# Will this change to a Trainium2 kernel pass its check?

The kernel runs 3 model parts in a row (tinyllama, hgrn, minicpm2) on the 8 cores of one Trainium2 chip. It is written with Tile and Bass and kept as a source tree under src/, which a build step joins into one file. The check builds it, runs it in the instruction-level simulator with the race detector on, and compares the outputs with a reference. The source before the change passes.

## The change

~~~diff
--- a/src/common/consts.py
+++ b/src/common/consts.py
@@ -9,7 +9,7 @@
         self.eye32, self.eye = tile("const", "eye32", [128, 128], F32), tile("const", "eye", [128, 128])
         self.mask32, self.mask = tile("const", "mask32", [128, 128], F32), tile("const", "mask", [128, 128])
         self.own = tile("const", "own", [72, 24], F32)
-        self.minus_half = tile("const", "minus_half", [128, 1], F32)
+        self.minus_half, self.half = (tile("const", n, [128, 1], F32) for n in ("minus_half", "half"))
     def load(self, dst, table):
         nc, sem = self.cx.nc, self.cx.tc.alloc_semaphore(dst.name.split("/")[-1] + "_in")
         src = nc.inline_tensor(table.astype(np.float32), name=dst.name.split("/")[-1] + "_table")
@@ -18,6 +18,7 @@
     def identity(self):
         cx, nc = self.cx, self.cx.nc
         here = self.load(self.eye32, np.eye(128))
+        cx.dve.tick(nc.vector.memset(self.half[:], 0.5))
         self.half_ready = cx.dve.tick(nc.vector.memset(self.minus_half[:], -0.5))
         cx.hold(nc.vector, here)
         self.ready = cx.dve.tick(nc.vector.tensor_copy(self.eye[:], self.eye32[:]))
--- a/src/common/rows.py
+++ b/src/common/rows.py
@@ -11,6 +11,6 @@
     return out
 def join_halves(cx, every, col, n, *after):
     v = every.rearrange("p (c h) f -> p c h f", h=2)
-    cx.hold(cx.nc.vector, *after)
-    return cx.dve.tick(cx.nc.vector.tensor_copy(v[64:128, :, 0, col : col + n], v[0:64, :, 1, col : col + n]))
+    cx.hold_pool(*after)
+    return cx.pool.tick(cx.nc.gpsimd.tensor_copy(v[64:128, :, 0, col : col + n], v[0:64, :, 1, col : col + n]))
 
--- a/src/hgrn/gates.py
+++ b/src/hgrn/gates.py
@@ -54,15 +54,16 @@
     s.gated = m
     cx.hold(nc.scalar, m, s.b_f)
     th = cx.act.tick(nc.scalar.activation(soft[:, 0, :], gate[:, 2, :], ACT.Tanh, bias=p.b_f[0:rows, h : h + 1], scale=0.5))
+    cx.hold(nc.scalar, th)
+    keep = cx.act.tick(nc.scalar.activation(soft[:, 1, :], soft[:, 0, :], ACT.Identity, bias=cx.consts.half[0:rows], scale=0.5))
     side = cx.act.tick(nc.scalar.activation(gate[:, 0, :], gate[:, 0, :], ACT.Silu))
     cx.hold(nc.vector, th)
-    keep = tick(nc.vector.tensor_scalar(soft[:, 1, :], soft[:, 0, :], 0.5, 0.5, ALU.mult, ALU.add))
     lose = tick(nc.vector.tensor_scalar(soft[:, 2, :], soft[:, 0, :], -0.5, 0.5, ALU.mult, ALU.add))
     cx.hold(nc.vector, lose)
     feed = tick(nc.vector.scalar_tensor_tensor(gate[:, 1, :], gate[:, 1, :], s.vectors.col("h_b_u", 2)[0:rows, h : h + 1], soft[:, 2, :], ALU.add, ALU.mult))
     trail, last = p.trail[i % 2][0:rows, h, :], p.trail[(i - 1) % 2][0:rows, h, T - 1 : T]
-    cx.hold(nc.vector, feed, s.trailed[h], *(s.trail_free if i == 0 else ()))
+    cx.hold(nc.vector, feed, keep, s.trailed[h], *(s.trail_free if i == 0 else ()))
     s.trailed[h] = tick(nc.vector.tensor_tensor_scan(trail, soft[:, 1, :], gate[:, 1, :], last if i else 0.0, ALU.mult, ALU.add))
-    cx.hold(nc.vector, s.trailed[h], side)
-    s.done[h] = s.gate_free[h] = tick(nc.vector.tensor_tensor(p.sm[i][0:rows, T * h : T * h + T], trail, gate[:, 0, :], ALU.mult))
+    cx.hold_pool(s.trailed[h], side)
+    s.done[h] = s.gate_free[h] = cx.pool.tick(nc.gpsimd.tensor_tensor(p.sm[i][0:rows, T * h : T * h + T], trail, gate[:, 0, :], ALU.mult))
 
~~~

## Review

The change moves join_halves and the last product of the gates to the pool engine and moves keep to the scalar engine. Only the diff has been printed so far. What does src/hgrn/gates.py hold before the change, and which waits, counters and tiles surround the moved instructions?

~~~text
$ cat -n src/hgrn/gates.py | sed -n '1,75p'
1	from src.common.norm import gathered_root, row
2	from src.common.pipes import chain
3	from src.common.types import ACT, ALU
4	from src.common.rows import join_halves
5	from src.hgrn.config import D, HALF, OWN, T, operand
6	def join_columns(cx, s):
7	    w, here = cx.stream.get("yuf")
8	    half, room = cx.stream.get("yu_half")
9	    for j in range(2):
10	        cx.hold_pool(here, *room)
11	        s.half = cx.pool.tick(cx.nc.gpsimd.tensor_copy(half[:, :, HALF * j : HALF * j + HALF], w[:, :, OWN * j + 128 : OWN * j + OWN]))
12	def gates(cx, s, i):
13	    nc, p = cx.nc, s.p
14	    w, here = cx.stream.get("yuf")
15	    half, _ = cx.stream.get("yu_half")
16	    x, arrived = p.y0T[i], s.y0T[i]
17	    cols = p.cols[:, 3 * (i % 2) : 3 * (i % 2) + 3]
18	    joined = join_halves(cx, x[:], T, T, arrived)
19	    r = gathered_root(cx, cols, x[:], 8, D, 128, arrived)
20	    (a, free_a), (b, free_b) = cx.arena.wide.take(), cx.arena.wide.take()
21	    tiles = operand(x)
22	    marks = []
23	    for j in range(5):
24	        out = a.f[:, T * j : T * j + T] if j < 3 else b.f[0 : (128, HALF)[j - 3], T * (j - 3) : T * (j - 2)]
25	        c = OWN * j if j < 3 else 2 * OWN + 128
26	        block = (lambda k: half[:, k, :]) if j == 3 else (lambda k: w[:, k, c : c + (128 if j < 3 else HALF)])
27	        inst = chain(cx, out, [(block(k), tiles[k]) for k in range(12)], {0: [s.half if j == 3 else here, arrived, *(free_a if j < 3 else free_b)], 8: [joined]})
28	        marks.append(cx.pe.tick(inst))
29	        if j == 1:
30	            line = row(cx, p.row[i][:], cols[:, 2:3], r)
31	        if j == 2:
32	            _recur(cx, s, i, 0, a.f[:, 0:384].rearrange("p (j t) -> p j t", t=T), None, line, marks[2])
33	            cx.arena.wide.give(a, s.gated)
34	        if j < 4:
35	            yield
36	    if i == 2:
37	        cx.stream.free("yuf", marks[4])
38	        cx.stream.free("yu_half", marks[4])
39	    f = b.f
40	    _recur(cx, s, i, 1, f[0:64, 0:T], (f[64:128, 0:T], f[0:64, T : 2 * T]), line, marks[4])
41	    cx.arena.wide.give(b, s.gated)
42	    s.s[i] = s.done[0], s.done[1]
43	def _recur(cx, s, i, h, y, uf, line, mark):
44	    nc, p, rows = cx.nc, s.p, (128, 64)[h]
45	    gate, soft, tick = p.gate[h], p.soft[h], cx.dve.tick
46	    r = p.row[i][:]
47	    cx.hold(nc.vector, mark, line, s.gate_free[h])
48	    if uf is None:
49	        m = tick(nc.vector.tensor_tensor(gate[:], y, r.unsqueeze(1).to_broadcast([128, 3, T]), ALU.mult))
50	    else:
51	        tick(nc.vector.tensor_tensor(gate[:, 0, :], y, r[0:64], ALU.mult))
52	        tick(nc.vector.tensor_tensor(gate[:, 1, :], uf[0], r[64:128], ALU.mult))
53	        m = tick(nc.vector.tensor_tensor(gate[:, 2, :], uf[1], r[0:64], ALU.mult))
54	    s.gated = m
55	    cx.hold(nc.scalar, m, s.b_f)
56	    th = cx.act.tick(nc.scalar.activation(soft[:, 0, :], gate[:, 2, :], ACT.Tanh, bias=p.b_f[0:rows, h : h + 1], scale=0.5))
57	    side = cx.act.tick(nc.scalar.activation(gate[:, 0, :], gate[:, 0, :], ACT.Silu))
58	    cx.hold(nc.vector, th)
59	    keep = tick(nc.vector.tensor_scalar(soft[:, 1, :], soft[:, 0, :], 0.5, 0.5, ALU.mult, ALU.add))
60	    lose = tick(nc.vector.tensor_scalar(soft[:, 2, :], soft[:, 0, :], -0.5, 0.5, ALU.mult, ALU.add))
61	    cx.hold(nc.vector, lose)
62	    feed = tick(nc.vector.scalar_tensor_tensor(gate[:, 1, :], gate[:, 1, :], s.vectors.col("h_b_u", 2)[0:rows, h : h + 1], soft[:, 2, :], ALU.add, ALU.mult))
63	    trail, last = p.trail[i % 2][0:rows, h, :], p.trail[(i - 1) % 2][0:rows, h, T - 1 : T]
64	    cx.hold(nc.vector, feed, s.trailed[h], *(s.trail_free if i == 0 else ()))
65	    s.trailed[h] = tick(nc.vector.tensor_tensor_scan(trail, soft[:, 1, :], gate[:, 1, :], last if i else 0.0, ALU.mult, ALU.add))
66	    cx.hold(nc.vector, s.trailed[h], side)
67	    s.done[h] = s.gate_free[h] = tick(nc.vector.tensor_tensor(p.sm[i][0:rows, T * h : T * h + T], trail, gate[:, 0, :], ALU.mult))
~~~

The change calls hold_pool and cx.pool, whose definitions have not been printed yet. Where over the whole of src/ are hold_pool, the pool counter, gpsimd, join_halves, gate_free and done set and used?

~~~text
$ grep -rnE 'hold_pool|\.pool\b|gpsimd|join_halves|gate_free|\.done\b' src
src/minicpm2/project.py:4:from src.common.rows import join_halves
src/minicpm2/project.py:13:    joined = join_halves(cx, x[:], N, N, s.xall)
src/minicpm2/project.py:33:    cx.hold_pool(s.hidden_free)
src/minicpm2/project.py:34:    s.q_clear = cx.pool.tick(cx.nc.gpsimd.memset(s.p.q[:], 0.0))
src/minicpm2/weights.py:25:        nc.gpsimd.dma_start(out=p.cs[:, j, :], in_=ins[n].rearrange("o e -> (o e)").partition_broadcast(N)).then_inc(sem, 16)
src/minicpm2/ffn.py:4:from src.common.rows import join_halves
src/minicpm2/ffn.py:12:    joined = join_halves(cx, x[:], N, N, s.x1all)
src/minicpm2/entry.py:14:        cx.hold_pool(*s.early_free)
src/minicpm2/entry.py:15:        clear = cx.pool.tick(nc.gpsimd.memset(x[:], 0.0))
src/schedule.py:34:    t.vectors = h.vectors = m.vectors = Vectors(cx, "late", names, pieces, cx.nc.gpsimd)
src/schedule.py:35:    t.own = Vectors(cx, "own_g", ["g", "g+"], t_weights.own_pieces(cx, ti), cx.nc.gpsimd)
src/schedule.py:51:    h.y0all, h.y0T, h.y0, h.trailed, h.done, h.gate_free = t.y0all, t.y0T, t.y0, [None, None], [None, None], [None, None]
src/common/norm.py:10:    cx.hold_pool(m, cx.consts.ready)
src/common/norm.py:11:    return cx.pool.tick(nc.gpsimd.tensor_tensor(out, mean, cx.consts.minus_half[0:n], ALU.pow))
src/common/rows.py:12:def join_halves(cx, every, col, n, *after):
src/common/vectors.py:10:        self.cleared = self.cx.pool.tick(self.cx.nc.gpsimd.memset(self.stage[:], 0.0))
src/common/exchange.py:12:        cx, pool = self.cx, self.cx.nc.gpsimd
src/common/exchange.py:26:        self.cx.hold(self.cx.nc.gpsimd, self.opened, *self.ends(""))
src/common/context.py:11:        self.pe, self.act, self.dve, self.pool = self.counters = [Progress(self, n) for n in ("pe", "act", "dve", "pool")]
src/common/context.py:30:    def hold_pool(self, *marks):
src/common/context.py:31:        self.hold(self.nc.gpsimd, self.pool.now(), *marks)
src/tinyllama/weights.py:40:    pool, sem = cx.nc.gpsimd, cx.tc.alloc_semaphore("xown_in")
src/tinyllama/weights.py:41:    x, pid = cx.inputs("tinyllama")["x"].rearrange("(i p) n -> p i n", p=T), cx.pid(cx.nc.gpsimd)
src/tinyllama/ffn_in.py:9:        cx.hold_pool(here, *room)
src/tinyllama/ffn_in.py:10:        s.half = cx.pool.tick(cx.nc.gpsimd.tensor_copy(half[:, :, HALF * j : HALF * j + HALF], w[:, :, 128 * WHOLE : FF]))
src/hgrn/gates.py:4:from src.common.rows import join_halves
src/hgrn/gates.py:10:        cx.hold_pool(here, *room)
src/hgrn/gates.py:11:        s.half = cx.pool.tick(cx.nc.gpsimd.tensor_copy(half[:, :, HALF * j : HALF * j + HALF], w[:, :, OWN * j + 128 : OWN * j + OWN]))
src/hgrn/gates.py:18:    joined = join_halves(cx, x[:], T, T, arrived)
src/hgrn/gates.py:42:    s.s[i] = s.done[0], s.done[1]
src/hgrn/gates.py:47:    cx.hold(nc.vector, mark, line, s.gate_free[h])
src/hgrn/gates.py:67:    s.done[h] = s.gate_free[h] = tick(nc.vector.tensor_tensor(p.sm[i][0:rows, T * h : T * h + T], trail, gate[:, 0, :], ALU.mult))
src/hgrn/output.py:15:    cx.hold_pool(s.y0[i], p.b_o_in, *s.flow_free)
src/hgrn/output.py:16:    res = cx.pool.tick(nc.gpsimd.tensor_tensor(p.res[:, i, :], p.y0[i][:, 0:OWN], p.b_o[:], ALU.add))
src/hgrn/output.py:19:            cx.hold_pool(*s.msg_free)
src/hgrn/output.py:20:            s.x1m_clear = cx.pool.tick(nc.gpsimd.memset(p.x1m[t][64:128, T : 2 * T], 0.0))
src/hgrn/weights.py:20:    cx.nc.gpsimd.dma_start(out=p.b_o[:], in_=cx.inputs("hgrn")["b_o"][:].partition_broadcast(128)).then_inc(sem, 16)
src/hgrn/ffn_in.py:4:from src.common.rows import join_halves
src/hgrn/ffn_in.py:10:    joined = join_halves(cx, x[:], T, T, arrived)
~~~

The lines show that join_halves is called in minicpm2/project.py, minicpm2/ffn.py, hgrn/gates.py and hgrn/ffn_in.py, and that hold_pool in context.py waits on pool.now() plus the given marks. How do Progress, hold and tick count and wait?

~~~text
$ cat -n src/common/context.py | sed -n '1,70p'
1	from contextlib import ExitStack, contextmanager
2	from src.common.arena import Arena
3	from src.common.exchange import Exchange
4	from src.common.order import Holds, Progress
5	class Context:
6	    def __init__(self, tc, ins, outs):
7	        self.tc, self.nc, self.ins, self.outs = tc, tc.nc, ins, outs
8	        self.stack = ExitStack()
9	        self.arena = Arena(tc.nc, self.stack)
10	        self.section, self.hold = None, Holds(self)
11	        self.pe, self.act, self.dve, self.pool = self.counters = [Progress(self, n) for n in ("pe", "act", "dve", "pool")]
12	        self.exchange = Exchange(self)
13	        self.pids = {}
14	        self.stream = self.consts = self.squared = None
15	    def pid(self, engine):
16	        if engine.engine not in self.pids:
17	            self.pids[engine.engine] = engine.partition_id()
18	        return self.pids[engine.engine]
19	    def progress(self):
20	        return [c.now() for c in self.counters]
21	    @contextmanager
22	    def critical(self, name):
23	        self.section, self.arena.touched, done = name, {}, {}
24	        for c in self.counters:
25	            c.count = 0
26	        with self.tc.tile_critical(name=name, done=done):
27	            yield
28	            for m in filter(None, self.progress()):
29	                done[m.sem, m.value] = [x.tensor[:] for x in self.arena.touched.values()]
30	    def hold_pool(self, *marks):
31	        self.hold(self.nc.gpsimd, self.pool.now(), *marks)
32	    def inputs(self, layer):
33	        return {k[len(layer) + 1 :]: v for k, v in self.ins.items() if k.startswith(layer + "_")}
~~~

The lines show that each critical section resets counters. How do Progress and Holds in order.py choose semaphores and waits, and is the wait on the same engine dropped?

~~~text
$ cat -n src/common/order.py | sed -n '1,75p'
1	from collections import namedtuple
2	Mark = namedtuple("Mark", "sem value section", defaults=(None,))
3	class Progress:
4	    def __init__(self, cx, name):
5	        self.cx, self.sem, self.count = cx, cx.tc.alloc_semaphore(name), 0
6	    def tick(self, inst):
7	        inst.then_inc(self.sem, 1)
8	        self.count += 1
9	        return self.now()
10	    def now(self):
11	        return Mark(self.sem, self.count, self.cx.section) if self.count else None
12	class Holds:
13	    def __init__(self, cx):
14	        self.cx, self.passed = cx, {}
15	    def __call__(self, engine, *marks):
16	        for m in marks:
17	            if m is None or m.section not in (None, self.cx.section):
18	                continue
19	            key = engine.engine, m.sem.name, m.section
20	            if self.passed.get(key, 0) < m.value:
21	                engine.wait_ge(m.sem, m.value)
22	                self.passed[key] = m.value
23	def run(*stages):
24	    for s in stages:
25	        for _ in s:
26	            pass
27	def step(*stages):
28	    for s in stages:
29	        next(s, None)
30	def pause(gaps):
31	    for _ in range(gaps):
32	        yield
33	def weave(main, *others):
34	    left = list(others)
35	    for _ in main:
36	        while left:
37	            if next(left[0], left) is left:
38	                left.pop(0)
39	                continue
40	            break
41	    run(*left)
~~~

The grep showed that schedule.py hands trailed, done and gate_free to the hgrn state at line 51. In what order are gates, output and the feed-forward parts of hgrn built, and which sends stand between them?

~~~text
$ cat -n src/schedule.py | sed -n '80,159p'
80	    t.vectors.turn()
81	    t.own.turn()
82	    step(attends[2], attends[2])
83	    run(outputs[1])
84	    step(x1s[0])
85	    weave(attends[2], x1s[0])
86	    run(outputs[2])
87	    step(x1s[1])
88	    t_in.join_columns(cx, t)
89	    weave(ins[0], x1s[1], pause(5), x1s[2])
90	    run(ins[1])
91	    h_weights.forget_bias(cx, h)
92	    m_weights.shape_rotary(cx, m.p)
93	    run(ins[2])
94	    run(outs[0], outs[1])
95	    weave(outs[2], pause(2), t.ends[0])
96	    run(t.ends[1])
97	def recurrence(cx, t, h):
98	    three = range(3)
99	    h.glu_done, h.trail_free = t.glu_done, [t.down[2]]
100	    h_gates.join_columns(cx, h)
101	    gates, h.x1s = ([f(cx, h, i) for i in three] for f in (h_gates.gates, h_output.finish))
102	    part = cx.exchange.ends("part")
103	    run(gates[0])
104	    step(t.ends[2])
105	    weave(gates[1], t.ends[2])
106	    h.msg_free, h.flow_free = cx.exchange.ends("y0"), [t.y0[2]]
107	    run(h_output.output(cx, h, 0, 0, *part))
108	    run(gates[2])
109	    run(h_output.output(cx, h, 1, 1, *part))
110	    step(h.x1s[0])
111	    weave(h_output.output(cx, h, 2, 0, *cx.exchange.ends("s0")), h.x1s[0])
112	    run(h.x1s[1])
113	def recurrence_feed_forward(cx, h):
114	    ins = [h_in.ffn_in(cx, h, i) for i in range(3)]
115	    weave(ins[0], pause(4), h.x1s[2])
116	    h_out.send_y0(cx, h, 0)
117	    run(h_out.ffn_out(cx, h, 0, 1, *cx.exchange.ends("s1")))
118	    run(ins[1])
119	    h_out.send_y0(cx, h, 1)
120	    run(h_out.ffn_out(cx, h, 1, 0, *cx.exchange.ends("s2")))
121	    h_out.finish(cx, h, 0)
122	    h_out.send_y0(cx, h, 2)
123	    run(ins[2])
124	    h_out.send_y1(cx, h, 0)
125	    run(h_out.ffn_out(cx, h, 2, 1, *cx.exchange.ends("half0")))
126	    cx.stream.free("h_wd", cx.pe.now())
127	def decode_attention(cx, h, m):
128	    keys = m_cache.turn_keys(cx, m)
129	    for _ in range(5):
130	        step(keys)
131	    h_out.finish(cx, h, 1)
132	    h_out.finish(cx, h, 2)
133	    m.y1, m.early_free, m.hidden_free = h.y1[2], [h.x1[2]], cx.pe.now()
134	    m_entry.entry(cx, m)
135	    m.seen["x"] = m.xall
136	    m_project.clear_queries(cx, m)
137	    run(keys)
138	    m_warm.warm_up(cx, m, 6)
139	    h_out.send_y1(cx, h, 1)
140	    h_out.send_y1(cx, h, 2)
141	    m_project.project(cx, m)
142	    m_warm.warm_up(cx, m, 4)
143	    m_scores.scores(cx, m)
144	    m_warm.warm_up(cx, m, 10)
145	    m_values.values(cx, m)
146	    m_warm.warm_up(cx, m, 16)
147	    arrived(cx, [*h.p.y0all, *h.p.y1all], [*h.y0all.values(), *h.y1all.values(), m.mixall])
148	def decode_feed_forward(cx, m):
149	    m_output.output(cx, m)
150	    m_warm.warm_up(cx, m, 14)
151	    m_ffn.ffn_in(cx, m)
152	    m_warm.warm_up(cx, m, 12)
153	    m_ffn.ffn_out(cx, m)
154	    cx.exchange.finish()
155	    arrived(cx, [m.p.y2all], [m.y2all])
156	def arrived(cx, tiles, marks):
157	    sp = cx.nc.sync
158	    cx.hold(sp, *marks)
159	    sp.clobber_nop([sp.lower_ap(t[:]) for t in tiles])
~~~

The grep showed hgrn/output.py holding the pool engine for res and x1m, beside the moved product that writes p.sm. Who reads p.sm and the marks in s.s, and what does the pool engine wait for there?

~~~text
$ cat -n src/hgrn/output.py | sed -n '1,60p'
1	from src.common.norm import squares
2	from src.common.pipes import turn_out
3	from src.common.reduce import add_parts, groups_of, send_partial
4	from src.common.types import ALU, F32
5	from src.hgrn.config import HALF, OWN, T
6	def output(cx, s, i, slot, *free):
7	    p = s.p
8	    w, here = cx.stream.get("wo2")
9	    lhs = [p.sm[i][:, 0:T], p.sm[i][0:HALF, T : 2 * T]]
10	    s.mixed[i] = yield from send_partial(cx, f"s{i}", p.stage[slot], p.mixed[i], groups_of(OWN), lhs, [w[:, 0, :], w[0:HALF, 1, :]], here, *s.s[i], *free)
11	    if i == 2:
12	        cx.stream.free("wo2", cx.pe.now())
13	def finish(cx, s, i):
14	    nc, p = cx.nc, s.p
15	    cx.hold_pool(s.y0[i], p.b_o_in, *s.flow_free)
16	    res = cx.pool.tick(nc.gpsimd.tensor_tensor(p.res[:, i, :], p.y0[i][:, 0:OWN], p.b_o[:], ALU.add))
17	    if i == 0:
18	        for t in range(3):
19	            cx.hold_pool(*s.msg_free)
20	            s.x1m_clear = cx.pool.tick(nc.gpsimd.memset(p.x1m[t][64:128, T : 2 * T], 0.0))
21	    bank, m = add_parts(cx, p.mixed[i], slice(0, T), s.mixed[i])
22	    xb = p.xb[i % 2]
23	    cx.hold(nc.vector, m, res, s.x1_turned.get(i - 2))
24	    b = cx.dve.tick(nc.vector.tensor_tensor(xb[:], bank.f[:, 0:OWN], p.res[:, i, :], ALU.add))
25	    s.x1[i] = cx.dve.tick(nc.vector.tensor_tensor(p.x1[:, i, :], bank.f[:, 0:OWN], p.res[:, i, :], ALU.add))
26	    cx.arena.wide.give(bank, s.x1[i])
27	    yield
28	    cx.hold(nc.scalar, *s.msg_free)
29	    end = turn_out(cx, xb, OWN, p.x1m[i], s.vectors.col("h_g_m", 2), b)
30	    s.x1_turned[i] = cx.pe.now()
31	    stat = squares(cx, p.junk[:, 0:OWN], p.x1[:, i, :], p.x1m[i][:].bitcast(F32)[:, 128:129], s.x1[i])
32	    s.x1all[i] = cx.exchange.gather(f"x1_2{i}", p.x1all[i][:], p.x1m[i][:], end, stat, s.x1m_clear)
~~~

The lines show that Holds drops marks of other sections and waits already passed by the same engine. Moving join_halves moves its hold on arrived from vector to pool. Does hgrn/ffn_in.py give arrived to its later readers, and does PE wait on joined?

~~~text
$ cat -n src/hgrn/ffn_in.py | sed -n '1,50p'
1	from src.common.glu import glu_columns
2	from src.common.norm import gathered_root, row
3	from src.common.pipes import chain
4	from src.common.rows import join_halves
5	from src.hgrn.config import BLOCKS, D, T, operand
6	def ffn_in(cx, s, i):
7	    nc, p = cx.nc, s.p
8	    w, here = cx.stream.get("h_wgu")
9	    x, arrived = p.x1all[i], s.x1all[i]
10	    joined = join_halves(cx, x[:], T, T, arrived)
11	    cols = p.cols[:, 6 + 3 * (i % 2) : 9 + 3 * (i % 2)]
12	    r = gathered_root(cx, cols, x[:], 8, D, 128, arrived)
13	    tiles = operand(x)
14	    g, u = cx.arena.wide.take(), cx.arena.wide.take()
15	    for b in range(2 * BLOCKS):
16	        (bank, free), at = (g, u)[b // BLOCKS], b % BLOCKS
17	        inst = chain(cx, bank.f[:, T * at : T * at + T], [(w[:, k, 128 * b : 128 * b + 128], tiles[k]) for k in range(12)], {0: [*free, here, arrived], 8: [joined]})
18	        m = cx.pe.tick(inst)
19	        if b == 1:
20	            line = row(cx, p.row[i][:], cols[:, 2:3], r)
21	        if b < 2 * BLOCKS - 1:
22	            yield
23	    if i == 2:
24	        cx.stream.free("h_wgu", m)
25	    blocks = lambda v: v.rearrange("p (b t) -> p b t", t=T)
26	    read, s.glu_done = glu_columns(cx, p.glu, blocks(p.hid[i][:]), blocks(g[0].f), blocks(u[0].f), p.row[i][:], BLOCKS, 128, m, line, s.glu_done)
27	    cx.arena.wide.give(g[0], read)
28	    cx.arena.wide.give(u[0], read)
29	    s.hid[i] = s.glu_done
~~~

The grep put a join_halves on s.xall at line 13 of minicpm2/project.py. Which vector readers of that tile follow, and is s.xall handed to them by their own holds once the copy leaves the vector engine?

~~~text
$ cat -n src/minicpm2/project.py | sed -n '1,60p'
1	from src.common.norm import gathered_root
2	from src.common.pipes import chain, turn
3	from src.common.rope import rotate
4	from src.common.rows import join_halves
5	from src.common.types import ACT, ALU
6	from src.minicpm2.config import D, E, GROUPS, N, QKV, SCORE_SCALE
7	def operand(every):
8	    return [every[:, k, 0:N] for k in range(8)] + [every[:, 2 * k, N : 2 * N] for k in range(4)]
9	def project(cx, s):
10	    nc, p = cx.nc, s.p
11	    w, here = cx.stream.get("wqkv3")
12	    x = p.xall[0]
13	    joined = join_halves(cx, x[:], N, N, s.xall)
14	    r = gathered_root(cx, p.cols[0:N, 0:3], x[:], 8, D, N, s.xall)
15	    scale = p.cols[0:N, 2:3]
16	    bank, free = cx.arena.wide.take()
17	    m = cx.pe.tick(chain(cx, bank.f[0:N, 0:QKV], [(t, w[:, k, :]) for k, t in enumerate(operand(x))], {0: [*free, here, s.xall], 8: [joined]}))
18	    heads = bank.f[0:N, 0 : (GROUPS + 1) * E].rearrange("p (h e) -> p h e", e=E)
19	    read, end = rotate(cx, [p.rot[:, :, c, :] for c in range(2)], heads, p.cos[:], p.sin[:], scale, p.first[:], p.second[:], m, r, p.ready, s.hidden_free)
20	    cx.hold(nc.scalar, read)
21	    s.v = cx.act.tick(nc.scalar.activation(p.v[:], bank.f[0:N, (GROUPS + 1) * E : QKV], ACT.Copy, scale=scale))
22	    cx.arena.wide.give(bank, s.v)
23	    bank, m = turn(cx, [(lambda h, a=a: h[:, N * a : N * a + N], p.rot[:, a].rearrange("p c e -> p (c e)")) for a in range(GROUPS + 1)], end)
24	    cx.hold(nc.vector, m, s.q_clear)
25	    for c in range(2):
26	        half = slice(64 * c, 64 * c + 64)
27	        src = bank.h[half, 0 : (GROUPS + 1) * N].rearrange("p (a i c) -> p i a c", a=GROUPS + 1, c=2)[:, :, :, c]
28	        dst = p.q[half].rearrange("p (i s) -> p i s", s=78)[:, :, GROUPS * c : GROUPS * c + GROUPS]
29	        cx.dve.tick(nc.vector.tensor_scalar(dst, src[:, :, 0:GROUPS], SCORE_SCALE, None, ALU.mult))
30	        s.operands = cx.dve.tick(nc.vector.tensor_copy(p.k[half], src[:, :, GROUPS]))
31	    cx.arena.small.give(bank, s.operands)
32	def clear_queries(cx, s):
33	    cx.hold_pool(s.hidden_free)
34	    s.q_clear = cx.pool.tick(cx.nc.gpsimd.memset(s.p.q[:], 0.0))
~~~

The grep put a join_halves on s.x1all at line 12 of minicpm2/ffn.py. Which readers of that tile follow there, and is s.x1all handed to them by their own holds once the copy leaves the vector engine?

~~~text
$ cat -n src/minicpm2/ffn.py | sed -n '1,60p'
1	from src.common.glu import glu_rows
2	from src.common.norm import gathered_root
3	from src.common.pipes import chain, turn
4	from src.common.rows import join_halves
5	from src.common.types import ACT, ALU
6	from src.minicpm2.config import D, FF, FF_BLOCKS, FF_ROWS, N, OWN, RESIDUAL_SCALE
7	from src.minicpm2.project import operand
8	def ffn_in(cx, s):
9	    nc, p = cx.nc, s.p
10	    w, here = cx.stream.get("wgu3")
11	    x = p.xall[1]
12	    joined = join_halves(cx, x[:], N, N, s.x1all)
13	    r = gathered_root(cx, p.cols[0:N, 0:3], x[:], 8, D, N, s.x1all)
14	    banks = []
15	    for h in range(2):
16	        bank, free = cx.arena.wide.take()
17	        m = cx.pe.tick(chain(cx, bank.f[0:N, 0:FF], [(t, w[:, k, FF * h : FF * h + FF]) for k, t in enumerate(operand(x))], {0: [*free, here, s.x1all], 8: [joined]}))
18	        banks.append(bank)
19	    cx.stream.free("wgu3", m)
20	    g, u = (b.f[0:N, 0:FF] for b in banks)
21	    read, end = glu_rows(cx, p.hid[:], g, u, p.cols[0:N, 2:3], p.silu[:], m, r)
22	    for b in banks:
23	        cx.arena.wide.give(b, read, end)
24	    bank, m = turn(cx, [(lambda h, j=j: h[0:FF_ROWS, N * j : N * j + N], p.hid[:, j:FF:FF_BLOCKS]) for j in range(FF_BLOCKS)], end)
25	    cx.hold(nc.scalar, m)
26	    end = cx.act.tick(nc.scalar.activation(p.hT[:], bank.h[0:FF_ROWS, 0 : FF_BLOCKS * N], ACT.Copy))
27	    cx.arena.small.give(bank, end)
28	    s.hall = cx.exchange.gather("hid3", p.hall[:], p.hT[:], end)
29	def ffn_out(cx, s):
30	    nc, p = cx.nc, s.p
31	    w, here = cx.stream.get("wd3")
32	    bank, free = cx.arena.wide.take()
33	    m = cx.pe.tick(chain(cx, bank.f[0:N, 0:OWN], [(p.hall[:, k // FF_BLOCKS, N * (k % FF_BLOCKS) : N * (k % FF_BLOCKS) + N], w[:, k, :]) for k in range(8 * FF_BLOCKS)], {0: [*free, here, s.hall]}))
34	    cx.stream.free("wd3", m)
35	    cx.stream.free("wqkv3", m)
36	    cx.hold(nc.vector, m, s.x1)
37	    end = cx.dve.tick(nc.vector.scalar_tensor_tensor(p.y2[:], bank.f[0:N, 0:OWN], RESIDUAL_SCALE, p.x1[:], ALU.mult, ALU.add))
38	    cx.arena.wide.give(bank, end)
39	    s.y2all = cx.exchange.gather("y2", p.y2all[:], p.y2[:], end)
~~~

The grep put a pool power in common/norm.py, and the callers import gathered_root from there, the two in hgrn also row. Which engine reads the gathered tile there, with which holds, and how does row use its marks?

~~~text
$ cat -n src/common/norm.py | sed -n '1,45p'
1	from src.common.types import ACT, ALU, AX, EPS, F32
2	def squares(cx, junk, x, out, *after):
3	    cx.hold(cx.nc.scalar, cx.squared, *after)
4	    cx.squared = cx.act.tick(cx.nc.scalar.activation(junk, x, ACT.Square, accum_out=out))
5	    return cx.squared
6	def inverse_root(cx, out, mean, ss, width, *after):
7	    nc, n = cx.nc, out.shape[0]
8	    cx.hold(nc.vector, *after)
9	    m = cx.dve.tick(nc.vector.tensor_scalar(mean, ss, 1.0 / width, EPS, ALU.mult, ALU.add))
10	    cx.hold_pool(m, cx.consts.ready)
11	    return cx.pool.tick(nc.gpsimd.tensor_tensor(out, mean, cx.consts.minus_half[0:n], ALU.pow))
12	def gathered_root(cx, cols, every, slots, width, n, *after):
13	    nc = cx.nc
14	    pitch = every.shape[2] // 2
15	    parts = every[0:n].rearrange("p c f -> p (c f)").bitcast(F32).rearrange("p (c f) -> p f c", f=pitch)[:, pitch - 1, 0:slots]
16	    cx.hold(nc.vector, *after)
17	    m = cx.dve.tick(nc.vector.tensor_reduce(cols[:, 0:1], parts, AX.X, ALU.add))
18	    return inverse_root(cx, cols[:, 2:3], cols[:, 1:2], cols[:, 0:1], width, m)
19	def row(cx, out, scale, *after):
20	    nc = cx.nc
21	    bank, free = cx.arena.small.take()
22	    cx.hold(nc.tensor, *free, cx.consts.ready, *after)
23	    m = cx.pe.tick(nc.tensor.matmul(bank.f[:, 0:128], scale.to_broadcast([128, 128]), cx.consts.eye32[:], start=True, stop=True))
24	    cx.hold(nc.scalar, m)
25	    end = cx.act.tick(nc.scalar.activation(out, bank.f[:, 0:128], ACT.Copy))
26	    cx.arena.small.give(bank, end)
27	    return end
~~~

The lines of hgrn/output.py pass the marks s.s[i] to send_partial in common/reduce.py, and these marks now come from the pool counter. Which engine holds them there before it reads p.sm?

~~~text
$ cat -n src/common/reduce.py | sed -n '1,60p'
1	from src.common.types import ACT
2	def groups_of(own, rest=0):
3	    out = [(slice(2 * own * j, 2 * own * (j + 1)), lambda t, j=j: t[:, 2 * j : 2 * j + 2, 0:own], own) for j in range(4)]
4	    if rest:
5	        out.append((slice(8 * own, 8 * (own + rest)), lambda t: t[:, :, own : own + rest], rest))
6	    return out
7	def send_partial(cx, name, stage, every, groups, lhs, weights, *after):
8	    nc, pe, ends = cx.nc, cx.nc.tensor, []
9	    for j, (cols, part, shape) in enumerate(groups):
10	        bank, free = cx.arena.wide.take()
11	        cx.hold(pe, *free, *after)
12	        width = cols.stop - cols.start
13	        for k, (lhsT, w) in enumerate(zip(lhs, weights)):
14	            inst = pe.matmul(bank.f[:, 0:width], lhsT, w[:, cols], start=k == 0, stop=k == len(lhs) - 1)
15	        m = cx.pe.tick(inst)
16	        src = bank.f[:, 0:width].rearrange("p (c n) -> p c n", n=shape)
17	        if j % 2:
18	            cx.hold(nc.vector, m, *after)
19	            end = cx.dve.tick(nc.vector.tensor_copy(part(stage), src))
20	        else:
21	            cx.hold(nc.scalar, m, *after)
22	            end = cx.act.tick(nc.scalar.activation(part(stage), src, ACT.Copy))
23	        cx.arena.wide.give(bank, end)
24	        ends.append(end)
25	        yield
26	    return cx.exchange.scatter(name, every[:], stage[:].rearrange("p c n -> p (c n)"), *ends)
27	def add_parts(cx, every, rows, arrived):
28	    pe, n = cx.nc.tensor, every.shape[2]
29	    bank, free = cx.arena.wide.take()
30	    cx.hold(pe, *free, arrived, cx.consts.ready)
31	    for c in range(8):
32	        inst = pe.matmul(bank.f[0 : rows.stop - rows.start, 0:n], cx.consts.eye[:, rows], every[:, c, :], start=c == 0, stop=c == 7)
33	    return bank, cx.pe.tick(inst)
~~~

The chain in gates.py receives joined under key 8 in its waits, and turn_out comes from the same file. At which products does chain in common/pipes.py place these waits, and what do the other helpers hold?

~~~text
$ cat -n src/common/pipes.py | sed -n '1,50p'
1	from src.common.types import ACT
2	def warm(cx, count, rhs, *after):
3	    bank, free = cx.arena.wide.take()
4	    cx.hold(cx.nc.tensor, *free, *after)
5	    for _ in range(count):
6	        inst = cx.nc.tensor.matmul(bank.f[:, 0 : rhs.shape[-1]], cx.consts.eye[:], rhs, start=True, stop=True)
7	    cx.arena.wide.give(bank, cx.pe.tick(inst))
8	def chain(cx, out, pairs, waits=None):
9	    pe, last = cx.nc.tensor, len(pairs) - 1
10	    for k, (lhsT, rhs) in enumerate(pairs):
11	        if waits and k in waits:
12	            cx.hold(pe, *waits[k])
13	        inst = pe.matmul(out, lhsT, rhs, start=k == 0, stop=k == last)
14	    return inst
15	def turn(cx, blocks, *after):
16	    pe, bank = cx.nc.tensor, cx.arena.small.take()
17	    bank, free = bank
18	    cx.hold(pe, *free, cx.consts.ready, *after)
19	    for out, in_ in blocks:
20	        k = in_.shape[0]
21	        lo = in_.base_partition()
22	        inst = pe.transpose(out(bank.h), in_, cx.consts.eye[lo : lo + k, lo : lo + k])
23	    return bank, cx.pe.tick(inst)
24	def turn_out(cx, x, width, out, gains, *after):
25	    nc, n = cx.nc, x.shape[0]
26	    widths = [min(128, width - 128 * b) for b in range(-(-width // 128))]
27	    bank, mark = turn(cx, [(lambda h, b=b, w=w: h[0:w, n * b : n * b + n], x[:, 128 * b : 128 * b + w]) for b, w in enumerate(widths)], *after)
28	    cx.hold(nc.scalar, mark)
29	    for b, w in enumerate(widths):
30	        inst = nc.scalar.activation(out[0:w, n * b : n * b + n], bank.h[0:w, n * b : n * b + n], ACT.Copy, scale=gains[0:w, b : b + 1])
31	        end = cx.act.tick(inst)
32	    cx.arena.small.give(bank, end)
33	    return end
~~~

PE holds joined before product 8 in every printed caller, the vector reader of each gathered tile has its own hold, and PE, vector and scalar hold s.s in send_partial. Acceptance of the shifted pool copy by the simulator stays open; hgrn/output.py line 20 already has a pool memset on partitions 64 to 127. The question left is whether the changed kernel passes the check.

## Verdict

1. The change moves join_halves and the gates' last product from vector to pool, moves keep to scalar, and adds const tile half.
2. Join: join_halves now holds arrived on pool instead of vector, but gathered_root holds its own mark on vector in all four callers (gates 19, hgrn ffn_in 12, project 14, minicpm2 ffn 13). PE holds joined before product 8. Closed.
3. Product: pool holds trailed and side. send_partial 11 holds s.s on PE before reading sm. Line 47 holds gate_free before gate is rewritten, which also covers trail. Closed.
4. keep: scalar holds th; the scan holds keep. The next keep follows m, hence gate_free, trailed and the old scan. Closed.
5. half is written on vector in identity, beside minus_half, and read in recurrence; Holds drops foreign marks, so the boundary orders it (context 26-29). The rules of tile_critical were not read, so likely safe.
6. Blocking: in schedule.py the x1all and xall sends precede the joins. Entry and send code of minicpm2 was not read, so likely.
7. The heaviest open risk is the 64-partition shift on pool; no printed line forbids it. It likely passes.

Forecast: passes.

## The check

~~~text
tile_stack_tinyllama_hgrn_minicpm2.py: 45 modules, 1479 lines
Relative error of output 0 in the simulator: 4.346e-03
Relative error of output 1 in the simulator: 6.054e-03
Relative error of output 2 in the simulator: 5.971e-03
1 passed
~~~

## What the pass rests on

The changed kernel passed, with relative errors of 4.346e-03, 6.054e-03 and 5.971e-03. One of the waits that the change adds is keep, by which the scan on vector waits for the scalar write of soft. Which lines of lib/concourse show whether RaceCondition judges by order of semaphores or by simulated time?

~~~text
$ grep -rnE 'RaceCondition|race_detect|race detector|happens.before' lib/concourse
(library or docs, not printed)
~~~

Where does keep stand in the hold before the scan, and does another wait on the scalar counter come between th and the scan?

~~~text
$ cat -n src/hgrn/gates.py | sed -n '43,70p'
43	def _recur(cx, s, i, h, y, uf, line, mark):
44	    nc, p, rows = cx.nc, s.p, (128, 64)[h]
45	    gate, soft, tick = p.gate[h], p.soft[h], cx.dve.tick
46	    r = p.row[i][:]
47	    cx.hold(nc.vector, mark, line, s.gate_free[h])
48	    if uf is None:
49	        m = tick(nc.vector.tensor_tensor(gate[:], y, r.unsqueeze(1).to_broadcast([128, 3, T]), ALU.mult))
50	    else:
51	        tick(nc.vector.tensor_tensor(gate[:, 0, :], y, r[0:64], ALU.mult))
52	        tick(nc.vector.tensor_tensor(gate[:, 1, :], uf[0], r[64:128], ALU.mult))
53	        m = tick(nc.vector.tensor_tensor(gate[:, 2, :], uf[1], r[0:64], ALU.mult))
54	    s.gated = m
55	    cx.hold(nc.scalar, m, s.b_f)
56	    th = cx.act.tick(nc.scalar.activation(soft[:, 0, :], gate[:, 2, :], ACT.Tanh, bias=p.b_f[0:rows, h : h + 1], scale=0.5))
57	    cx.hold(nc.scalar, th)
58	    keep = cx.act.tick(nc.scalar.activation(soft[:, 1, :], soft[:, 0, :], ACT.Identity, bias=cx.consts.half[0:rows], scale=0.5))
59	    side = cx.act.tick(nc.scalar.activation(gate[:, 0, :], gate[:, 0, :], ACT.Silu))
60	    cx.hold(nc.vector, th)
61	    lose = tick(nc.vector.tensor_scalar(soft[:, 2, :], soft[:, 0, :], -0.5, 0.5, ALU.mult, ALU.add))
62	    cx.hold(nc.vector, lose)
63	    feed = tick(nc.vector.scalar_tensor_tensor(gate[:, 1, :], gate[:, 1, :], s.vectors.col("h_b_u", 2)[0:rows, h : h + 1], soft[:, 2, :], ALU.add, ALU.mult))
64	    trail, last = p.trail[i % 2][0:rows, h, :], p.trail[(i - 1) % 2][0:rows, h, T - 1 : T]
65	    cx.hold(nc.vector, feed, keep, s.trailed[h], *(s.trail_free if i == 0 else ()))
66	    s.trailed[h] = tick(nc.vector.tensor_tensor_scan(trail, soft[:, 1, :], gate[:, 1, :], last if i else 0.0, ALU.mult, ALU.add))
67	    cx.hold_pool(s.trailed[h], side)
68	    s.done[h] = s.gate_free[h] = cx.pool.tick(nc.gpsimd.tensor_tensor(p.sm[i][0:rows, T * h : T * h + T], trail, gate[:, 0, :], ALU.mult))
~~~

The grep pointed to race_detector.pyi and bass_interp.py but did not show whether RaceCondition judges by semaphores or by time, so that stays open. Gates.py line 65 holds keep, and lines 60 to 64 hold th and lose on vector. Does the kernel fail once keep leaves line 65?

The change moves keep from vector to scalar. Line 58 of src/hgrn/gates.py writes soft[:, 1, :] there, and the scan at line 66 reads it on vector. The mark keep in line 65 is what makes vector wait for that write. The marks th, lose and feed come from an earlier scalar activation or from vector, so they do not cover it, and side is held on pool after the scan. Without keep the write and the read are unordered, likely a RaceCondition on soft_a between scalar and vector.

~~~diff
--- a/src/hgrn/gates.py
+++ b/src/hgrn/gates.py
@@ -62,7 +62,7 @@
     cx.hold(nc.vector, lose)
     feed = tick(nc.vector.scalar_tensor_tensor(gate[:, 1, :], gate[:, 1, :], s.vectors.col("h_b_u", 2)[0:rows, h : h + 1], soft[:, 2, :], ALU.add, ALU.mult))
     trail, last = p.trail[i % 2][0:rows, h, :], p.trail[(i - 1) % 2][0:rows, h, T - 1 : T]
-    cx.hold(nc.vector, feed, keep, s.trailed[h], *(s.trail_free if i == 0 else ()))
+    cx.hold(nc.vector, feed, s.trailed[h], *(s.trail_free if i == 0 else ()))
     s.trailed[h] = tick(nc.vector.tensor_tensor_scan(trail, soft[:, 1, :], gate[:, 1, :], last if i else 0.0, ALU.mult, ALU.add))
     cx.hold_pool(s.trailed[h], side)
     s.done[h] = s.gate_free[h] = cx.pool.tick(nc.gpsimd.tensor_tensor(p.sm[i][0:rows, T * h : T * h + T], trail, gate[:, 0, :], ALU.mult))
~~~

Data race: the run likely stops with a RaceCondition on soft_a, between the Identity activation on scalar that writes it and the scan on vector that reads it, in the recurrence section.

~~~text
tile_stack_tinyllama_hgrn_minicpm2.py: 45 modules, 1479 lines
E   concourse.bass_interp.WorkerRaceCondition: Worker process crashed during simulation: 1 (exit code 1), 2 (exit code 1), 3 (exit code 1), 4 (exit code 1), 5 (exit code 1), 6 (exit code 1), 7 (exit code 1), 8 (exit code 1)
E   Worker 1 raised bass_rust.RaceCondition: Single-core race (core 0)
E   READ(timed_kernel/soft_a_214) without proper synchronization with prior op WRITE(timed_kernel/soft_a_214) which is Activation instruction #91, but this READ is only synchronized with Activation instructions through #90.
E   Prior Instruction I-2084 : ACT Activation wait:S[act]>=86 out=[dt.float32@timed_kernel/soft_a_214_set+128:[[384, 128], [1, 128]]] in=[dt.float32@timed_kernel/soft_a_214_set:[[384, 128], [1, 128]], dt.float32@timed_kernel/half_100_set:[[1, 128], [1, 1]], 0.5, 0] func=ActivationFunctionType.Identity  update:S[act]++1 layer=timed_kernel
E   Current Instruction I-2091 : DVE TensorScalarPtr wait:S[dve]>=134 out=[dt.float32@timed_kernel/trail0_221_set:[[256, 128], [1, 128]]] in=[dt.float32@timed_kernel/soft_a_214_set+128:[[384, 128], [1, 128]], 0, dt.float32@timed_kernel/gate_a_212_set+128:[[384, 128], [1, 128]]] op0=AluOpType.mult reverse0=False op1=AluOpType.add reverse1=False apply_transpose=False is_tensor_scalar_addr=False is_scalar_tensor_tensor=True is_tensor_tensor_scan=True negate_second_output=False  update:S[dve]++1 layer=timed_kernel
E   Prior WRITE AP: PhysicalAccessPattern(ap=[[384, 128], [1, 128]], offset=128, dtype=dt.float32, dynamic_ap_info=None, memref='timed_kernel/soft_a_214', memsetref='timed_kernel/soft_a_214_set', shape_register=None, bass_ap=None)
E   Current READ AP: PhysicalAccessPattern(ap=[[384, 128], [1, 128]], offset=128, dtype=dt.float32, dynamic_ap_info=None, memref='timed_kernel/soft_a_214', memsetref='timed_kernel/soft_a_214_set', shape_register=None, bass_ap=None)
E   Shadow view of prior WRITE:950
E   Shadow view of current READ:950
E   Prior Instruction Traceback:
E     File "test_sim_stack_tinyllama_hgrn_minicpm2.py", line 1161, in test_tile_stack_tinyllama_hgrn_minicpm2
E       _rtest()
E     File "test_sim_stack_tinyllama_hgrn_minicpm2.py", line 867, in test_tile_stack_tinyllama_hgrn_minicpm2
E       _ret = tile_stack_tinyllama_hgrn_minicpm2_kernel(tc, ins, outs)
E     File "src/main.py:6, in tile_stack_tinyllama_hgrn_minicpm2_kernel
E       schedule__build(tc, ins, outs)
E     File "src/schedule.py:19, in schedule__build
E       schedule__recurrence(cx, t, h)
E     File "src/schedule.py:103, in schedule__recurrence
E       common_order__run(gates[0])
E     File "src/common/order.py:25, in common_order__run
E       for _ in s:
E     File "src/hgrn/gates.py:32, in hgrn_gates__gates
E       hgrn_gates___recur(cx, s, i, 0, a.f[:, 0:384].rearrange("p (j t) -> p j t", t=hgrn_config__T), None, line, marks[2])
E     File "src/hgrn/gates.py:58, in hgrn_gates___recur
E       keep = cx.act.tick(nc.scalar.activation(soft[:, 1, :], soft[:, 0, :], common_types__ACT.Identity, bias=cx.consts.half[0:rows], scale=0.5))
E   Current Instruction Traceback:
E     File "test_sim_stack_tinyllama_hgrn_minicpm2.py", line 1161, in test_tile_stack_tinyllama_hgrn_minicpm2
E       _rtest()
E     File "test_sim_stack_tinyllama_hgrn_minicpm2.py", line 867, in test_tile_stack_tinyllama_hgrn_minicpm2
E       _ret = tile_stack_tinyllama_hgrn_minicpm2_kernel(tc, ins, outs)
E     File "src/main.py:6, in tile_stack_tinyllama_hgrn_minicpm2_kernel
E       schedule__build(tc, ins, outs)
E     File "src/schedule.py:19, in schedule__build
E       schedule__recurrence(cx, t, h)
E     File "src/schedule.py:103, in schedule__recurrence
E       common_order__run(gates[0])
E     File "src/common/order.py:25, in common_order__run
E       for _ in s:
E     File "src/hgrn/gates.py:32, in hgrn_gates__gates
...
E     File "src/hgrn/gates.py:66, in hgrn_gates___recur
E       s.trailed[h] = tick(nc.vector.tensor_tensor_scan(trail, soft[:, 1, :], gate[:, 1, :], last if i else 0.0, common_types__ALU.mult, common_types__ALU.add))
E   caused by RuntimeError: in instruction I-2091: OpDebugInfo(OpDebugInfoData { op_name: None, tensorizer_id: None, filename: Some("tile_stack_tinyllama_hgrn_minicpm2.py"), lineno: Some(572), bass_funcname: Some("hgrn_gates___recur"), kernel_name: Some("test_tile_stack_tinyllama_hgrn_minicpm2:timed_kernel"), 
E   (The other workers' errors are in this exception's `raised`, and on stderr.)
1 failed
~~~

## Why

In src/hgrn/gates.py the change moves the write of soft[:, 1, :] from vector to scalar (line 58), while the scan at line 66 still reads it on vector. Line 65 makes vector hold keep, a count of semaphore act. The changed kernel passed. With keep alone taken out of line 65, the run raised RaceCondition on soft_a: the write was Activation instruction 91, and the scan's read was synchronized with Activation only through 90. That run isolates this wait; no run isolates the waits around the pool copy in join_halves or the pool product into sm, or the order of the new tile half.

In both passing versions the scan stood behind a wait on the counter of the engine that wrote soft[:, 1, :], at that write's count or later; in the failing one it stopped one short.

Read before the verdict: src/hgrn/gates.py:1-75, src/common/context.py:1-70, src/common/order.py:1-75, src/schedule.py:80-159, src/hgrn/output.py:1-60, src/hgrn/ffn_in.py:1-50, src/minicpm2/project.py:1-60, src/minicpm2/ffn.py:1-60, src/common/norm.py:1-45, src/common/reduce.py:1-60, src/common/pipes.py:1-50.
